# Will this change to a Trainium2 kernel pass its check?

The kernel runs 3 model parts in a row (eva02, sana, gemma270) on the 8 cores of one Trainium2 chip. It is written with Tile and Bass and kept as a source tree under src/, which a build step joins into one file. The check builds it, runs it in the instruction-level simulator with the race detector on, and compares the outputs with a reference. The source before the change passes.

## The change

~~~diff
--- a/src/common/consts.py
+++ b/src/common/consts.py
@@ -29,9 +29,8 @@
         s.dve.wait(s.dve, n)
         for p in (0, 64):
             s.dve.sig(nc.vector.memset(self.first[p:p + 1, :], 1.0))
-        s.uses(self.first)
     def cast(self, s, i):
         s.dve.wait_dma(self.landed[i], 16)
-        s.uses(self.full, self.half, self.small)
+        s.uses(self.full, self.half)
         return s.dve.sig(self.nc.vector.tensor_copy(self.half[:, i], self.full[:, i]))
 
--- a/src/eva02/attention.py
+++ b/src/eva02/attention.py
@@ -17,38 +17,36 @@
     pr.read[6], pr.read[7] = b[0:1], b[1:2]
     pr.scale((K, 0), a)
     pr.scale((Q, 0))
-    pr.part((V, 0), (0, 1), eight)
+    pr.part((K, 1), every, (0, 1, 2, 3, 4))
     pr.turn((K, 0))
     pr.turn((Q, 0))
-    pr.part((V, 0), (2, 3), (0, 1, 2))
+    pr.part((K, 1), every, (5, 6, 7))
     mx.pairs.read = {2: a, 0: pr.read[0] + pr.read[1]}
     for u in ((K, 0), (Q, 0)):
         s.pe.wait(*pr.turned[u])
     mx.unit(0, 0, 2)
-    pr.part((V, 0), (2, 3), (3, 4, 5, 6, 7))
+    pr.scale((K, 1), b)
+    pr.part((Q, 1), every, (0, 1, 2))
     mx.unit(1, 0, 0)
-    pr.part((K, 1), every, (0, 1, 2))
+    pr.part((Q, 1), every, (3, 4))
+    pr.turn((K, 1))
     mx.unit(2, 0, 2)
-    pr.part((K, 1), every, (3, 4, 5))
+    pr.part((Q, 1), every, (5, 6, 7))
+    env.stream.lift("start", s, s.pe, pr.last)
     mx.unit(3, 0, 0)
-    pr.part((K, 1), every, (6, 7))
-    pr.scale((K, 1), b)
-    pr.part((Q, 1), every, (0, 1, 2, 3))
-    pr.turn((K, 1))
-    pr.part((Q, 1), every, (4, 5))
+    pr.part((V, 0), (0, 1), eight)
     s.pe.wait(*pr.turned[K, 1])
     mx.unit(0, 1, 2)
-    pr.part((Q, 1), every, (6, 7))
-    env.stream.lift("start", s, s.pe, pr.last)
+    pr.scale((Q, 1))
+    pr.part((V, 0), (2, 3), eight)
     mx.unit(1, 1, 0)
-    pr.scale((Q, 1))
-    pr.part((V, 1), every, (0, 1, 2))
+    pr.part((V, 1), every, (0, 1))
+    pr.turn((Q, 1))
+    mx.unit(2, 1, 2)
+    pr.part((V, 1), every, (2, 3))
     pr.values(0, 6)
-    mx.unit(2, 1, 2)
-    pr.turn((Q, 1))
-    pr.part((V, 1), every, (3, 4))
     mx.unit(3, 1, 0)
-    pr.part((V, 1), every, (5, 6, 7))
+    pr.part((V, 1), every, (4, 5, 6, 7))
     mx.pairs.read[1] = pr.read[2]
     mx.pairs.read[3] = pr.read[6] + pr.read[7]
 def run(env, s, t):
--- a/src/eva02/layer.py
+++ b/src/eva02/layer.py
@@ -1,4 +1,7 @@
 from src.eva02 import attention, gate, hidden, mlp_in, own_norm
+def load(env, t):
+    with env.lanes.section("e_load") as s:
+        own_norm.load(env, s, t, lambda n: env.ins["eva02_" + n])
 def run(env, t, ex):
     section, g = env.lanes.section, lambda n: env.ins["eva02_" + n]
     with section("e_norm") as s:
--- a/src/eva02/own_norm.py
+++ b/src/eva02/own_norm.py
@@ -5,7 +5,20 @@
 from src.common.warm import spin
 from src.eva02.config import EPS, half
 from src.eva02.tables import expand
-def loads(env, s, t, g):
+def load(env, s, t, g):
+    nc, c = env.nc, env.consts
+    zero = s.pool.sig(nc.gpsimd.memset(t["m_row"][:], 0.0))
+    s.pool.sig(nc.gpsimd.memset(t["parts"][:], 0.0))
+    queues(env, s, t, g)
+    c.start(s)
+    s.pe.wait(s.dve, s.dve.n)
+    spin(nc, s, env.arena, 3, c.ones, t["m_row"][:, 0:512], 1, [(s.pool, zero)])
+    s.pool.wait_dma(env.sem("x3"), 16)
+    s.pool.sig(nc.gpsimd.memset(t["m_row"][0:1, 0:1], 0.0))
+    s.hold(s.pool, s.pool.n, t["parts"])
+    s.hold(s.pool, zero, t["m_row"])
+    s.reads(t["x4"], t["vrow"], t["angles"], t["x_own"], env.rows.tile, c.full, c.half, c.small, c.first)
+def queues(env, s, t, g):
     nc, c = env.nc, env.consts
     x = lambda i: nc.sync.dma_start(out=t["x4"][:, i], in_=g("x")[i * 128:i * 128 + 128, :]).then_inc(env.sem(f"x{i}"), 16)
     def row(at, n, name):
@@ -54,13 +67,8 @@
         return s.dve, s.dve.sig(self.nc.vector.tensor_scalar(out=out, in0=src, scalar1=m["mv"][:, 1:2], scalar2=m["rs"][:, 0:1], op0=ADD, op1=MULT))
 def run(env, s, t, g):
     nc, ar, c, x = env.nc, env.arena, env.consts, t["x4"]
-    loads(env, s, t, g)
-    c.start(s)
-    zero = s.pool.sig(nc.gpsimd.memset(t["m_row"][:], 0.0))
-    s.hold(s.pool, s.pool.sig(nc.gpsimd.memset(t["parts"][:], 0.0)), t["parts"])
     expand(env, s, t)
-    s.pe.wait(s.dve, s.dve.n)
-    warm = lambda n: spin(nc, s, ar, 3, c.ones, t["m_row"][:, 0:512], n, [(s.pool, zero)])
+    warm = lambda n: spin(nc, s, ar, 3, c.ones, t["m_row"][:, 0:512], n, [])
     norms = {i: RowNorm(env, s, f"e_a{i}", EPS) for i in (0, 2, 3)}
     norms[1] = ActNorm(env, s, "e_a1", EPS, x[:, 1], t["junk"][:])
     pe_read, act_read = {}, {}
@@ -94,14 +102,15 @@
     norms[1].finish()
     s.pe.wait(s.dve, c.cast(s, 0))
     chunk(2, 0)
+    columns(env, s, t)
     turn(0)
+    warm(2)
     chunk(2, 1)
     norms[2].finish()
     evacuate(0)
-    columns(env, s, t)
     gains(env, s, t, range(0, 4))
     turn(1)
-    warm(2)
+    warm(1)
     chunk(3, 0, 1)
     evacuate(1)
     norms[3].finish()
@@ -119,7 +128,7 @@
     added()
     c.cast(s, 1)
     nc.scalar.preload_act_table_set("natural_log_exp_and_others")
-    s.uses(t["m_row"], x, t["xh"], t["junk"], t["x_own"], env.rows.tile, t["angles"], t["vrow"])
+    s.uses(t["m_row"], x, t["xh"], t["junk"], t["angles"], t["vrow"])
 def columns(env, s, t):
     nc, ps = env.nc, env.arena.bank(6)[:, 0:16]
     s.pe.wait_dma(env.sem("vrow"), 32)
--- a/src/eva02/project.py
+++ b/src/eva02/project.py
@@ -1,7 +1,7 @@
 from src.common.ops import FN, MULT
 from src.eva02.config import half
 Q, K, V = 0, 1, 2
-BANK = {(K, 0): 0, (Q, 0): 1, (V, 0): 2, (K, 1): 3, (Q, 1): 2, (V, 1): 3}
+BANK = {(K, 0): 0, (Q, 0): 1, (K, 1): 2, (Q, 1): 3, (V, 0): 2, (V, 1): 3}
 TURN = {(K, 0): 6, (Q, 0): 7, (K, 1): 6, (Q, 1): 7}
 class Projections:
     def __init__(self, env, s, t, gained):
--- a/src/schedule.py
+++ b/src/schedule.py
@@ -42,6 +42,7 @@
     env.stream.then("h_mlp", lambda s: cache.load_values(env, s, t, 0))
     env.stream.then("stats", lambda s: cache.load_values(env, s, t, 1))
     y0, y1 = (Gathered(env, f"y{i}", t[n], w, outs[i]) for i, (n, w) in enumerate((("y", 1024), ("y1", 1152))))
+    eva02_layer.load(env, t)
     with exchange.opened(env.tc, t, [y0.rows, y1.rows]) as cc, env.tc.manual_schedule(engines={mybir.EngineType.Pool}):
         ex = exchange.Exchange(env.tc, cc)
         sana_layer.enter_section(env, t, ex, eva02_layer.run(env, t, ex))
~~~

## Review

The change moves the norm loads into a new section e_load before the exchange opens, and reorders the projections and PSUM banks. This look is to find how own_norm.py loads, warms and orders its engines before the change.

~~~text
$ cat -n src/eva02/own_norm.py | sed -n '1,80p'
1	import concourse.bass as bass
2	from src.common.linear import accumulate
3	from src.common.norm import RowNorm
4	from src.common.ops import ADD, FN, MULT
5	from src.common.warm import spin
6	from src.eva02.config import EPS, half
7	from src.eva02.tables import expand
8	def loads(env, s, t, g):
9	    nc, c = env.nc, env.consts
10	    x = lambda i: nc.sync.dma_start(out=t["x4"][:, i], in_=g("x")[i * 128:i * 128 + 128, :]).then_inc(env.sem(f"x{i}"), 16)
11	    def row(at, n, name):
12	        nc.scalar.dma_start(out=t["vrow"][:, at:at + n], in_=g(name)[:].unsqueeze(0)).then_inc(env.sem("vrow" + "2" * (at >= 2048)), 16)
13	    c.load(nc.scalar, 0)
14	    row(0, 1024, "g_a")
15	    row(1024, 1024, "b_a")
16	    for i, n in enumerate("qkv"):
17	        row(2048 + 128 * i, 128, f"b_{n}")
18	    nc.scalar.preload_act_table_set("abs_reciprocal_sqrt_and_small")
19	    for i in range(3):
20	        x(i)
21	    env.stream.pump(s, 1)
22	    x(3)
23	    env.stream.pump(s, 2)
24	    pid = nc.sync.partition_id()
25	    for i, n in enumerate(("cos", "sin")):
26	        for part in range(2):
27	            first = pid % 2 * 512 if part == 0 else 512 - pid % 2 * 512
28	            src = g(n)[bass.ds(first, 512), :].rearrange("(t p) c -> p t c", p=128)
29	            nc.sync.dma_start(out=t["angles"][:, i, part * 4:part * 4 + 4], in_=src).then_inc(env.sem(f"angles{i}"), 16)
30	    c.load(nc.sync, 1)
31	    nc.sync.dma_start(out=t["x_own"][:], in_=g("x")[bass.ds(pid // 2 * 128, 128), :]).then_inc(env.sem("x_own"), 16)
32	    env.vec_a.load(s, nc.sync, True)
33	    env.rows.load(nc.sync)
34	    env.vec_b.load(s, nc.sync, False)
35	class ActNorm:
36	    def __init__(self, env, s, site, eps, x, junk):
37	        self.nc, self.s, self.m, self.eps, self.x, self.junk = env.nc, s, env.norms[site], env.consts.eps[eps], x, junk
38	        self.width = x.shape[-1]
39	        s.uses(*self.m.values())
40	    def mean(self):
41	        mv = self.m["mv"]
42	        a = self.s.act.sig(self.nc.scalar.activation(out=self.junk, in_=self.x, func=FN.Identity, accum_out=mv[:, 0:1]))
43	        self.s.act.wait(self.s.act, a)
44	        self.minus = self.s.act.sig(self.nc.scalar.mul(mv[:, 1:2], mv[:, 0:1], -1.0 / self.width))
45	    def finish(self):
46	        nc, s, m = self.nc, self.s, self.m
47	        s.act.wait(s.act, self.minus)
48	        a = s.act.sig(nc.scalar.activation(out=self.junk, in_=self.x, func=FN.Square, bias=m["mv"][:, 1:2], scale=1.0, accum_out=m["st"][:, 0:1]))
49	        s.act.wait(s.act, a)
50	        self.ready = s.act.sig(nc.scalar.activation(out=m["rs"][:], in_=m["st"][:, 0:1], func=FN.Abs_reciprocal_sqrt, bias=self.eps, scale=1.0 / self.width))
51	    def apply(self, out, src):
52	        s, m = self.s, self.m
53	        s.dve.wait(s.act, self.ready)
54	        return s.dve, s.dve.sig(self.nc.vector.tensor_scalar(out=out, in0=src, scalar1=m["mv"][:, 1:2], scalar2=m["rs"][:, 0:1], op0=ADD, op1=MULT))
55	def run(env, s, t, g):
56	    nc, ar, c, x = env.nc, env.arena, env.consts, t["x4"]
57	    loads(env, s, t, g)
58	    c.start(s)
59	    zero = s.pool.sig(nc.gpsimd.memset(t["m_row"][:], 0.0))
60	    s.hold(s.pool, s.pool.sig(nc.gpsimd.memset(t["parts"][:], 0.0)), t["parts"])
61	    expand(env, s, t)
62	    s.pe.wait(s.dve, s.dve.n)
63	    warm = lambda n: spin(nc, s, ar, 3, c.ones, t["m_row"][:, 0:512], n, [(s.pool, zero)])
64	    norms = {i: RowNorm(env, s, f"e_a{i}", EPS) for i in (0, 2, 3)}
65	    norms[1] = ActNorm(env, s, "e_a1", EPS, x[:, 1], t["junk"][:])
66	    pe_read, act_read = {}, {}
67	    def chunk(i, *hs):
68	        s.dve.wait_dma(env.sem(f"x{i}"), 16)
69	        for h in hs:
70	            norms[i].chunk(x[:, i, half(h)])
71	    def turn(i):
72	        xh = t["xh"][:, i % 2]
73	        if i > 1:
74	            s.dve.wait(s.pe, pe_read[i - 2])
75	        s.pe.wait(*norms[i].apply(xh, x[:, i]))
76	        tiles = xh.rearrange("t (p k) -> t k p", k=8)
77	        for k in range(8):
78	            if i == 3 and k == 4:
79	                done = s.pe.sig(v)
80	                s.pe.wait(s.act, act_read[2])
~~~

Lines 55 to 63 show run() doing the loads, c.start, the two pool memsets, and defining the warm-up with its wait on zero. This look asks what the rest of run() does, where columns and the cast sit, and which tiles are declared at the end.

~~~text
$ cat -n src/eva02/own_norm.py | sed -n '80,159p'
80	                s.pe.wait(s.act, act_read[2])
81	            bank = ar.bank16(i - (i == 3 and k > 3))
82	            v = nc.tensor.transpose(bank[:, k * 128:k * 128 + 128], tiles[:, k], c.ident)
83	        pe_read[i] = s.pe.sig(v)
84	        return done if i == 3 else None
85	    def evacuate(i):
86	        s.act.wait(s.pe, pe_read[i])
87	        act_read[i] = s.act.sig(nc.scalar.copy(t[f"a{i // 2}"][:, i % 2].rearrange("p k c -> p (k c)"), ar.bank16(i)))
88	        if i == 1:
89	            s.hold(s.act, act_read[i], t["a0"], ar.pairs[0])
90	    s.act.wait_dma(env.sem("x1"), 16)
91	    norms[1].mean()
92	    chunk(0, 0, 1)
93	    norms[0].finish()
94	    norms[1].finish()
95	    s.pe.wait(s.dve, c.cast(s, 0))
96	    chunk(2, 0)
97	    turn(0)
98	    chunk(2, 1)
99	    norms[2].finish()
100	    evacuate(0)
101	    columns(env, s, t)
102	    gains(env, s, t, range(0, 4))
103	    turn(1)
104	    warm(2)
105	    chunk(3, 0, 1)
106	    evacuate(1)
107	    norms[3].finish()
108	    added = biases(env, s, t)
109	    turn(2)
110	    evacuate(2)
111	    first = turn(3)
112	    gains(env, s, t, range(4, 8))
113	    flat = t["a1"][:, 1].rearrange("p k c -> p (k c)")
114	    s.act.wait(s.pe, first)
115	    a = s.act.sig(nc.scalar.copy(flat[:, 0:512], ar.bank16(3)[:, 0:512]))
116	    s.dve.wait(s.pe, pe_read[3])
117	    d = s.dve.sig(nc.vector.tensor_copy(flat[:, 512:1024], ar.bank16(2)[:, 512:1024]))
118	    s.hold_all([(s.act, a), (s.dve, d)], t["a1"], ar.pairs[1])
119	    added()
120	    c.cast(s, 1)
121	    nc.scalar.preload_act_table_set("natural_log_exp_and_others")
122	    s.uses(t["m_row"], x, t["xh"], t["junk"], t["x_own"], env.rows.tile, t["angles"], t["vrow"])
123	def columns(env, s, t):
124	    nc, ps = env.nc, env.arena.bank(6)[:, 0:16]
125	    s.pe.wait_dma(env.sem("vrow"), 32)
126	    for i in range(2):
127	        row = t["vrow"][:, i * 1024:i * 1024 + 1024].rearrange("o (p k) -> o k p", k=8)
128	        for k in range(8):
129	            v = nc.tensor.matmul(ps[:, 8 * i + k:8 * i + k + 1], row[:, k], env.consts.ones[0:1, 0:1], start=True, stop=True)
130	    s.dve.wait(s.pe, s.pe.sig(v))
131	    env.gained = s.dve.sig(nc.vector.tensor_copy(t["gain"][:], ps[:, 0:8]))
132	    env.turned = s.dve.sig(nc.vector.tensor_copy(t["bias16"][:], ps[:, 8:16]))
133	def gains(env, s, t, ks):
134	    nc, w = env.nc, env.stream.peek(0)
135	    s.dve.wait(s.dve, env.gained)
136	    s.dve.wait_dma(*env.stream.landed(0))
137	    for k in ks:
138	        n = s.dve.sig(nc.vector.tensor_scalar(out=t["w_gain"][:, 0:2, k, :], in0=w[:, :, k, :], scalar1=t["gain"][:, k:k + 1], scalar2=None, op0=MULT))
139	    if k == 7:
140	        s.hold(s.dve, n, t["w_gain"], t["gain"], env.stream.slot(0))
141	def biases(env, s, t):
142	    nc, ar, loads = env.nc, env.arena, [env.stream.take(s) for _ in range(2)]
143	    s.pe.wait(s.dve, env.turned)
144	    s.pe.wait_dma(env.sem("vrow2"), 48)
145	    for i in range(3):
146	        w, out = loads[0][1][:, i] if i < 2 else loads[1][1], ar.bank(7)[:, i:i + 1]
147	        accumulate(nc, s, out, [(w[:, k, :], t["bias16"][:, k:k + 1]) for k in range(8)], last=False)
148	        v = nc.tensor.matmul(out, t["vrow"][:, 2048 + 128 * i:2176 + 128 * i], env.consts.ones[0:1, 0:1], start=False, stop=True)
149	    p = s.pe.sig(v)
150	    for load, _ in loads:
151	        env.stream.give(s, load, p)
152	    def added():
153	        s.dve.wait(s.pe, p)
154	        s.hold(s.dve, s.dve.sig(nc.vector.tensor_copy(t["bias"][:], ar.bank(7)[:, 0:3])), t["bias"], t["bias16"], ar.pairs[3])
155	    return added
156	def value_gains(env, s, t):
157	    nc, w = env.nc, env.stream.peek(1)
158	    s.dve.wait_dma(*env.stream.landed(1))
159	    for k in range(8):
~~~

Lines 80 to 155 show the end of run() declaring x_own and rows.tile by s.uses, and columns() writing bank 6. This look asks where in src/ section, reads and hold are defined.

~~~text
$ grep -rnE 'def (section|uses|reads|hold|hold_all|sig|wait|wait_dma|pump|lift|peek|take|give|landed|slot|then|spin)\(' src
src/common/rowbias.py:19:    def wait(self, s):
src/common/warm.py:1:def spin(nc, s, arena, bank, lhsT, rhs, n, ready):
src/common/stream.py:17:    def then(self, name, load):
src/common/stream.py:19:    def lift(self, name, s, lane, count):
src/common/stream.py:24:    def slot(self, n):
src/common/stream.py:36:    def pump(self, s, upto=None, after=None):
src/common/stream.py:54:    def peek(self, n):
src/common/stream.py:56:    def landed(self, n):
src/common/stream.py:58:    def take(self, s):
src/common/stream.py:64:    def give(self, s, n, count):
src/common/lanes.py:5:    def sig(self, inst):
src/common/lanes.py:9:    def wait(self, other, n):
src/common/lanes.py:13:    def wait_dma(self, sem, n):
src/common/lanes.py:21:    def hold(self, lane, n, *tensors):
src/common/lanes.py:23:    def hold_all(self, waits, *tensors):
src/common/lanes.py:26:    def uses(self, *tensors):
src/common/lanes.py:28:    def reads(self, *tensors):
src/common/lanes.py:46:    def section(self, name):
src/eva02/pairs.py:10:    def take(self):
~~~

The grep points to src/common/lanes.py for section, hold, uses and reads, and to stream.py for pump, lift and take. This look asks how the methods in lanes.py open a section, number the signals and declare tiles.

~~~text
$ cat -n src/common/lanes.py | sed -n '1,80p'
1	from contextlib import contextmanager
2	class Lane:
3	    def __init__(self, eng, sem):
4	        self.eng, self.sem, self.n, self.seen = eng, sem, 0, {}
5	    def sig(self, inst):
6	        inst.then_inc(self.sem, 1)
7	        self.n += 1
8	        return self.n
9	    def wait(self, other, n):
10	        if n > self.seen.get(id(other), 0):
11	            self.seen[id(other)] = n
12	            self.eng.wait_ge(other.sem, n)
13	    def wait_dma(self, sem, n):
14	        self.eng.wait_ge(sem, n)
15	class Section:
16	    def __init__(self, nc, sems):
17	        self.pe, self.act, self.dve, self.pool = (
18	            Lane(e, s) for e, s in zip((nc.tensor, nc.scalar, nc.vector, nc.gpsimd), sems)
19	        )
20	        self.done, self.all, self.read, self.late, self.norm_read = {}, [], [], [], {}
21	    def hold(self, lane, n, *tensors):
22	        self.done.setdefault((lane.sem, n), []).extend(t[:] for t in tensors)
23	    def hold_all(self, waits, *tensors):
24	        for w in waits:
25	            self.hold(*w, *tensors)
26	    def uses(self, *tensors):
27	        self.all.extend(tensors)
28	    def reads(self, *tensors):
29	        self.read.extend(tensors)
30	    def close(self):
31	        first = max(self.pe.n - 1, 1)
32	        for tensor, given in self.late:
33	            if not given():
34	                self.hold(self.pe, first, tensor)
35	        self.hold(self.dve, 1, *self.read)
36	        lanes = [x for x in (self.pe, self.act, self.dve, self.pool) if x.n]
37	        for x in lanes:
38	            self.hold(x, x.n, *self.all)
39	        return self.done
40	class Lanes:
41	    def __init__(self, tc):
42	        self.tc = tc
43	        self.sets = [[tc.alloc_semaphore(f"{e}{i}") for e in ("pe", "act", "dve", "pool")] for i in range(2)]
44	        self.turn = 0
45	    @contextmanager
46	    def section(self, name):
47	        s = Section(self.tc.nc, self.sets[self.turn])
48	        self.turn ^= 1
49	        done = {}
50	        with self.tc.tile_critical(name=name, done=done):
51	            yield s
52	            done.update(s.close())
~~~

This look asks how stream.py pumps, holds back and frees weight slots, since lift("start") moves and pump now runs inside the new section.

~~~text
$ cat -n src/common/stream.py | sed -n '1,80p'
1	from src.common.arena import BF16, SLOTS, SLOT
2	class Load:
3	    def __init__(self, shape, parts):
4	        self.shape, self.parts = shape, parts
5	class Stream:
6	    def __init__(self, tc, arena):
7	        self.nc, self.arena = tc.nc, arena
8	        self.filled = [tc.alloc_semaphore(f"filled{i}") for i in range(SLOTS)]
9	        self.level = [0] * SLOTS
10	        self.slots = [arena.place(f"slot{i}", [128, SLOT // 2], BF16, "ring", i * SLOT) for i in range(SLOTS)]
11	        self.fences, self.extras = {}, {}
12	        self.loads, self.issued, self.taken, self.credit, self.target = [], 0, 0, {}, {}
13	    def add(self, loads):
14	        self.loads += loads
15	    def fence(self, name):
16	        self.fences[name] = len(self.loads)
17	    def then(self, name, load):
18	        self.extras[name] = load
19	    def lift(self, name, s, lane, count):
20	        del self.fences[name]
21	        self.pump(s, after=(lane, count))
22	        if name in self.extras:
23	            self.extras[name](s)
24	    def slot(self, n):
25	        return self.slots[n % SLOTS]
26	    def view(self, n):
27	        shape = self.loads[n].shape
28	        size = 1
29	        for d in shape:
30	            size *= d
31	        flat = self.slot(n)[:, 0:size]
32	        if len(shape) == 1:
33	            return flat
34	        names = " ".join("abc"[:len(shape)])
35	        return flat.rearrange(f"p ({names}) -> p {names}", **dict(zip("abc", shape)))
36	    def pump(self, s, upto=None, after=None):
37	        if after:
38	            self.nc.sync.wait_ge(after[0].sem, after[1])
39	        while self.issued < min([upto or len(self.loads), len(self.loads), *self.fences.values()]):
40	            n = self.issued
41	            if n >= SLOTS:
42	                if n - SLOTS not in self.credit:
43	                    return
44	                lane, count = self.credit[n - SLOTS]
45	                if lane is not None:
46	                    self.nc.sync.wait_ge(lane.sem, count)
47	            view = self.view(n)
48	            for pick, src in self.loads[n].parts:
49	                self.nc.sync.dma_start(out=pick(view), in_=src).then_inc(self.filled[n % SLOTS], 16)
50	                self.level[n % SLOTS] += 16
51	            self.target[n] = self.level[n % SLOTS]
52	            s.hold(s.pe, max(s.pe.n, 1), self.slot(n))
53	            self.issued += 1
54	    def peek(self, n):
55	        return self.view(n)
56	    def landed(self, n):
57	        return self.filled[n % SLOTS], self.target[n]
58	    def take(self, s):
59	        n = self.taken
60	        self.taken += 1
61	        s.pe.wait_dma(self.filled[n % SLOTS], self.target[n])
62	        s.late.append((self.slot(n), lambda: n in self.credit))
63	        return n, self.view(n)
64	    def give(self, s, n, count):
65	        self.credit[n] = (s.pe, count)
66	        s.hold(s.pe, count, self.slot(n))
67	        self.pump(s)
68	    def settle(self):
69	        self.credit = {n: (None, 0) for n in self.credit}
70	def by_rows(src, k0, k1, pick=lambda v: v, cols=None, step=1):
71	    src = src[:, :] if cols is None else src[:, cols]
72	    out = []
73	    for k in range(k0, k1, step):
74	        n = min(step, k1 - k)
75	        part = src[k * 128:(k + n) * 128, :].rearrange("(k p) c -> p k c", k=n)
76	        out.append((lambda v, a=k - k0, b=k - k0 + n: pick(v)[:, a:b], part))
77	    return out
~~~

lanes.py shows reads held on the first dve signal and each section starting its lane counts at 0 on one of two semaphore sets; the new pool memset of m_row follows only the x3 wait. This look asks whether spin signals PE or declares m_row and bank 3.

~~~text
$ cat -n src/common/warm.py | sed -n '1,30p'
1	def spin(nc, s, arena, bank, lhsT, rhs, n, ready):
2	    for w in ready:
3	        s.pe.wait(*w)
4	    width = rhs.shape[-1]
5	    for _ in range(n):
6	        v = nc.tensor.matmul(arena.bank(bank)[:, 0:width], lhsT, rhs, start=True, stop=True)
7	    return s.pe.sig(v)
~~~

spin waits only for its ready list and signals PE. Sections open through tc.tile_critical with a done dictionary in lanes.py line 50, and docs may state how a critical section waits for its tiles. This look asks which pages in docs describe tile_critical and the done argument.

~~~text
$ grep -rnE 'tile_critical|done' docs
(library or docs, not printed)
~~~

The docs grep pointed to docs/trainium-docs/programming-models/02-tile.md lines 118 to 160 on critical sections and done. This look asks which engines wait at entry, and for which tiles and values.

~~~text
$ cat -n docs/trainium-docs/programming-models/02-tile.md | sed -n '114,166p'
(library or docs, not printed)
~~~

The Tile page lines 118 to 166 showed that, with done=, a body instruction waits for earlier work on its tensors, and that drains stay, with a warning, if a tensor written in the context is missing from done=. spin writes bank 3, which e_load does not list. The change also reorders the K, Q and V parts in attention.py and the PSUM banks. This look asks how attention.py stands before the change, including which waits precede each unit.

~~~text
$ cat -n src/eva02/attention.py | sed -n '1,80p'
1	from src.eva02.mixing import Mixing
2	from src.eva02.own_norm import value_gains
3	from src.eva02.pairs import Pairs
4	from src.eva02.project import K, Q, V, Projections
5	from src.eva02.scores import Maxima
6	from src.eva02.tables import tables
7	BEHIND = {1: [(4, 1)], 2: [(5, 0)], 3: [(5, 1), (6, 0)], 4: [(6, 1)], 5: [(7, 0)], 6: [(7, 1)]}
8	SCORES = {1: (0, 1), 9: (9, 10), 10: (), 11: (11, 12), 12: (), 13: (13, 14), 14: (), 16: ()}
9	PRODUCTS = {9: (8, 9), 10: (), 11: (10, 11), 12: (), 13: (12, 13), 14: (), 15: (14, 15), 16: ()}
10	def projections(env, s, t, pr, mx):
11	    every, eight = range(4), range(8)
12	    for i in (K, Q):
13	        pr.part((i, 0), (0, 1), eight)
14	    a, b = tables(env, s, t)
15	    for i in (K, Q):
16	        pr.part((i, 0), (2, 3), eight)
17	    pr.read[6], pr.read[7] = b[0:1], b[1:2]
18	    pr.scale((K, 0), a)
19	    pr.scale((Q, 0))
20	    pr.part((V, 0), (0, 1), eight)
21	    pr.turn((K, 0))
22	    pr.turn((Q, 0))
23	    pr.part((V, 0), (2, 3), (0, 1, 2))
24	    mx.pairs.read = {2: a, 0: pr.read[0] + pr.read[1]}
25	    for u in ((K, 0), (Q, 0)):
26	        s.pe.wait(*pr.turned[u])
27	    mx.unit(0, 0, 2)
28	    pr.part((V, 0), (2, 3), (3, 4, 5, 6, 7))
29	    mx.unit(1, 0, 0)
30	    pr.part((K, 1), every, (0, 1, 2))
31	    mx.unit(2, 0, 2)
32	    pr.part((K, 1), every, (3, 4, 5))
33	    mx.unit(3, 0, 0)
34	    pr.part((K, 1), every, (6, 7))
35	    pr.scale((K, 1), b)
36	    pr.part((Q, 1), every, (0, 1, 2, 3))
37	    pr.turn((K, 1))
38	    pr.part((Q, 1), every, (4, 5))
39	    s.pe.wait(*pr.turned[K, 1])
40	    mx.unit(0, 1, 2)
41	    pr.part((Q, 1), every, (6, 7))
42	    env.stream.lift("start", s, s.pe, pr.last)
43	    mx.unit(1, 1, 0)
44	    pr.scale((Q, 1))
45	    pr.part((V, 1), every, (0, 1, 2))
46	    pr.values(0, 6)
47	    mx.unit(2, 1, 2)
48	    pr.turn((Q, 1))
49	    pr.part((V, 1), every, (3, 4))
50	    mx.unit(3, 1, 0)
51	    pr.part((V, 1), every, (5, 6, 7))
52	    mx.pairs.read[1] = pr.read[2]
53	    mx.pairs.read[3] = pr.read[6] + pr.read[7]
54	def run(env, s, t):
55	    pairs = Pairs(s)
56	    pr = Projections(env, s, t, value_gains(env, s, t))
57	    mx, mix = Maxima(env, s, t, pairs), Mixing(env, s, t, pairs)
58	    projections(env, s, t, pr, mx)
59	    mx.prepare(0)
60	    mix.dots(0, 2)
61	    ahead = pairs.free(3)
62	    s.pe.wait(*pr.turned[Q, 1])
63	    p = mx.scores(4, 0, ahead)
64	    pr.values(1, 3)
65	    rows = mx.rows(0, 1)
66	    pairs.read[1] = rows + pr.read[3]
67	    mix.dots(1, 0)
68	    mx.reduce(4, 0, ahead, p)
69	    pairs.rotate((1, 0, 3))
70	    for n in range(1, 17):
71	        if n in (1, 8):
72	            if n == 8:
73	                mix.dots(n)
74	            for w in rows:
75	                s.pe.wait(*w)
76	        for m in SCORES.get(n, (n,)):
77	            mix.scores(m)
78	        for i, half in BEHIND.get(n, ()):
79	            pair = pairs.take()
80	            mx.reduce(i, half, pair, mx.scores(i, half, pair))
~~~

project.py line 4 sets BANK, which the change rewrites so that K1 and V0 share bank 2 and Q1 and V1 share bank 3. This look asks what part, scale, turn and values wait for before reusing a bank.

~~~text
$ cat -n src/eva02/project.py | sed -n '1,80p'
1	from src.common.ops import FN, MULT
2	from src.eva02.config import half
3	Q, K, V = 0, 1, 2
4	BANK = {(K, 0): 0, (Q, 0): 1, (V, 0): 2, (K, 1): 3, (Q, 1): 2, (V, 1): 3}
5	TURN = {(K, 0): 6, (Q, 0): 7, (K, 1): 6, (Q, 1): 7}
6	class Projections:
7	    def __init__(self, env, s, t, gained):
8	        self.env, self.s, self.t, self.gained = env, s, t, gained
9	        self.nc, self.ar, self.c = env.nc, env.arena, env.consts
10	        self.raw, self.scaled, self.rotated, self.turned, self.read = {}, {}, {}, {}, {}
11	        self.w = t["w_gain"]
12	    def part(self, u, tiles, ks):
13	        s, (i, ch) = self.s, u
14	        if tiles[0] == ks[0] == 0:
15	            for w in self.read.get(BANK[u], ()):
16	                s.pe.wait(*w)
17	        if i == V:
18	            s.pe.wait(s.dve, self.gained)
19	        first, end = tiles[0], tiles[-1] + 1
20	        out = self.ar.bank(BANK[u]).rearrange("p (j c) -> p j c", j=4)[:, first:end]
21	        src = self.t["b"][:, first:end] if ch else self.t[f"a{first // 2}"]
22	        for k in ks:
23	            v = self.nc.tensor.matmul(out, self.w[:, i, k, :], src[:, :, k, :], start=first == k == 0, stop=end == 4 and k == 7)
24	        if end == 4 and k == 7:
25	            self._raw(u, v)
26	    def _raw(self, u, last):
27	        nc, s, (i, ch) = self.nc, self.s, u
28	        self.last = s.pe.sig(last)
29	        s.act.wait(s.pe, self.last)
30	        out = self.t["raw"][:, i, half(ch)]
31	        self.raw[u] = s.act.sig(nc.scalar.activation(out=out, in_=self.ar.bank(BANK[u]), func=FN.Identity, bias=self.t["bias"][:, i:i + 1], scale=1.0))
32	        self.read[BANK[u]] = [(s.act, self.raw[u])]
33	    def scale(self, u, ready=()):
34	        nc, s, t, (i, ch), b = self.nc, self.s, self.t, u, len(self.scaled) % 2
35	        for x in ready:
36	            s.dve.wait(*x)
37	        s.dve.wait(s.act, self.raw[u])
38	        if b in self.rotated:
39	            s.dve.wait(s.pe, self.rotated[b])
40	        raw = t["raw"][:, i, half(ch)].unsqueeze(1).to_broadcast([128, 2, 512])
41	        self.scaled[u] = b, s.dve.sig(nc.vector.tensor_tensor(out=t["turn"][:, b], in0=raw, in1=t["trig"][:, :, half(ch)], op=MULT))
42	    def turn(self, u):
43	        nc, s, (i, ch), bank, (b, ready) = self.nc, self.s, u, TURN[u], self.scaled[u]
44	        for w in self.read.get(bank, ()):
45	            s.pe.wait(*w)
46	        s.pe.wait(s.dve, ready)
47	        for j, m in enumerate((self.c.ident, self.c.rot)):
48	            v = nc.tensor.matmul(self.ar.bank(bank), m, self.t["turn"][:, b, j], start=j == 0, stop=j == 1)
49	        self.rotated[b] = s.pe.sig(v)
50	        s.act.wait(s.pe, self.rotated[b])
51	        self.turned[u] = (s.act, s.act.sig(nc.scalar.copy(self.t["qk"][:, i, half(ch)], self.ar.bank(bank))))
52	        self.read[bank] = [self.turned[u]]
53	    def values(self, ch, bank):
54	        nc, s, t = self.nc, self.s, self.t
55	        s.pe.wait(s.act, self.raw[V, ch])
56	        for w in self.read.get(bank, ()):
57	            s.pe.wait(*w)
58	        for j in range(4):
59	            col = ch * 512 + j * 128
60	            v = nc.tensor.transpose(self.ar.bank16(bank)[:, j * 128:j * 128 + 128], t["raw"][:, V, col:col + 128], self.c.ident)
61	        p = s.pe.sig(v)
62	        s.act.wait(s.pe, p)
63	        out = t["val"][:, ch * 4:ch * 4 + 4].rearrange("p a b -> p (a b)")
64	        self.read[bank] = [(s.act, s.act.sig(nc.scalar.copy(out, self.ar.bank16(bank)[:, 0:512])))]
~~~

project.py showed bank reuse guarded by self.read and turn of K0 ordering PE behind DVE. The reordered units use PSUM pairs. This look asks what unit, rows and prepare in scores.py wait for.

~~~text
$ cat -n src/eva02/scores.py | sed -n '1,60p'
1	from src.common.ops import MAX, MIN, X
2	from src.eva02.config import half as columns
3	ROWS = [slice(0, 64), slice(64, 128)]
4	class Maxima:
5	    def __init__(self, env, s, t, pairs):
6	        self.s, self.t, self.nc, self.ar, self.c, self.pairs = s, t, env.nc, env.arena, env.consts, pairs
7	    def scores(self, i, half, pair):
8	        qk, banks = self.t["qk"], self.ar.pairs[pair]
9	        for h in range(2):
10	            r = ROWS[h]
11	            v = self.nc.tensor.matmul(banks[:, columns(h)], qk[r, 0, i * 128:i * 128 + 128], qk[r, 1, columns(half)], start=True, stop=True)
12	        return self.s.pe.sig(v)
13	    def reduce(self, i, half, pair, p):
14	        s = self.s
15	        s.dve.wait(s.pe, p)
16	        n = s.dve.sig(self.nc.vector.tensor_reduce(out=self.t["max_part"][:, i, half], in_=self.ar.pairs[pair][:].rearrange("p (h c) -> p h c", h=2), axis=X, op=MAX, negate=True))
17	        self.pairs.read[pair] = [(s.dve, n)]
18	    def unit(self, i, half, pair):
19	        self.reduce(i, half, pair, self.scores(i, half, self.pairs.free(pair)))
20	    def prepare(self, ch):
21	        nc, s, t = self.nc, self.s, self.t
22	        i4 = slice(ch * 4, ch * 4 + 4)
23	        s.dve.wait(s.dve, s.dve.n)
24	        out = t["max_neg"][:, :, i4].rearrange("p h i -> p i h")
25	        self.ready = s.dve.sig(nc.vector.tensor_tensor(out=out, in0=t["max_part"][:, i4, 0], in1=t["max_part"][:, i4, 1], op=MIN))
26	    def rows(self, ch, pair):
27	        nc, s, t = self.nc, self.s, self.t
28	        self.pairs.free(pair)
29	        s.pe.wait(s.dve, self.ready)
30	        ps = self.ar.bank(2 * pair)
31	        for h in range(2):
32	            for j in range(4):
33	                v = nc.tensor.matmul(ps[h * 64:h * 64 + 1, j * 128:j * 128 + 128], t["max_neg"][:, h, ch * 4 + j:ch * 4 + j + 1], self.c.ident, start=True, stop=True)
34	        p = s.pe.sig(v)
35	        c5 = columns(ch)
36	        s.dve.wait(s.pe, p)
37	        s.act.wait(s.pe, p)
38	        n = s.dve.sig(nc.vector.tensor_copy(t["m_row"][0:1, c5], ps[0:1, :]))
39	        a = s.act.sig(nc.scalar.copy(t["m_row"][64:65, c5], ps[64:65, :]))
40	        self.pairs.read[pair] = [(s.dve, n), (s.act, a)]
41	        return self.pairs.read[pair]
~~~

Two memsets of m_row on the pool lane and the PE reads by spin are the strongest suspect so far. The remaining order to settle is whether any pool instruction in e_load waits on PE after the spin. This look asks which lines of src/ make the pool lane wait.

~~~text
$ grep -rnE 'pool\.wait|gpsimd\.wait|pool\.sig|s\.pool' src
src/sana/enter.py:80:    s.pool.wait(s.pe, last[-1])
src/sana/enter.py:81:    s.pool.sig(nc.gpsimd.memset(t["vv"][:, :, :, 32:33], 1.0))
src/sana/enter.py:82:    s.pool.sig(nc.gpsimd.memset(t["bd"][:], 0.0))
src/sana/enter.py:104:    s.hold(s.pool, s.pool.sig(env.nc.gpsimd.memset(t["state"][64:128, 132:165], 0.0)), t["state"])
src/sana/attend.py:17:            s.pool.wait(s.pe, p)
src/gemma270/hand.py:15:    n = s.pool.sig(nc.gpsimd.tensor_scalar(out=one, in0=one, scalar1=1.0, scalar2=None, op0=ADD))
src/gemma270/hand.py:16:    mul = lambda out, a, b, k=1.0: s.pool.sig(nc.gpsimd.tensor_scalar(out=out, in0=a, scalar1=b, scalar2=k, op0=MULT, op1=MULT))
src/gemma270/hand.py:17:    s.pool.wait(s.pool, n)
src/gemma270/hand.py:27:        s.pool.sig(nc.gpsimd.tensor_scalar(out=t["mask"][:, 4 * b:4 * b + 4], in0=col, scalar1=MASK, scalar2=-MASK, op0=MULT, op1=ADD))
src/gemma270/hand.py:28:    n = s.pool.sig(nc.gpsimd.memset(t["k_new"][:], 0.0))
src/eva02/tables.py:5:        s.pool.wait_dma(env.sem(f"angles{i}"), 32)
src/eva02/tables.py:7:        env.expanded.append(s.pool.sig(nc.gpsimd.tensor_copy(out, t["angles"][:, i].unsqueeze(3).to_broadcast([128, 8, 32, 2]))))
src/eva02/tables.py:8:    s.hold(s.pool, env.expanded[1], t["expand"])
src/eva02/own_norm.py:59:    zero = s.pool.sig(nc.gpsimd.memset(t["m_row"][:], 0.0))
src/eva02/own_norm.py:60:    s.hold(s.pool, s.pool.sig(nc.gpsimd.memset(t["parts"][:], 0.0)), t["parts"])
src/eva02/own_norm.py:63:    warm = lambda n: spin(nc, s, ar, 3, c.ones, t["m_row"][:, 0:512], n, [(s.pool, zero)])
~~~

The grep over src/ showed before the change two memsets and the expand wait on angles in the eva02 pool lane, and no wait on PE there. What does the check report for the new pool write of m_row beside the PE read?

## Verdict

1. The change moves loads, c.start and the memsets into e_load, adds a spin there, adds a second pool memset of m_row[0:1, 0:1] after the x3 wait, and reorders the projections.
2. Projections: part() waits on self.read of its bank (project.py 14-16), and V0 after K1 and V1 after Q1 meet that test. scale waits on rotated (38-39); unit frees its pair (scores.py 19); the wait on turned[K, 1] stays. Closed.
3. The earlier lift: turn(K0) makes PE wait on DVE work issued after value_gains, so pr.last still covers the read of slot 1. Closed.
4. Bank 3 is written by spin but not listed in e_load; drains likely stay. Open, but likely only slower.
5. m_row: before, one memset preceded own_norm.py's spin of m_row, by the wait on (pool, zero). Now spin reads m_row[:, 0:512] on PE after that wait, and pool writes [0:1, 0:1] after x3 alone. Pool does not wait on PE, and x3 is queued on sync without PE. Tile puts no waits between two instructions of the same body. e_norm's spins also read it, and done lists m_row at zero, a count that pool reaches before that write.
6. This weighs most: an unordered read and write of the same bytes, although the value is the same.

Forecast: data race.

## The check

~~~text
tile_stack_eva02_sana_gemma270.py: 48 modules, 2161 lines
E   concourse.bass_interp.WorkerRaceCondition: Worker process crashed during simulation: 1 (exit code 1), 2 (exit code 1), 3 (exit code 1), 4 (exit code 1), 5 (exit code 1), 6 (exit code 1), 7 (exit code 1), 8 (exit code 1)
E   Worker 1 raised bass_rust.RaceCondition: Single-core race (core 0)
E   WRITE(timed_kernel/m_row_180) without proper synchronization with prior op READ(timed_kernel/m_row_180) which is PE instruction #1, but this WRITE is only synchronized with PE instructions through #0.
E   Prior Instruction I-310 :  PE Matmult wait:S[Pool_sequencer_88]>=1 out=[dt.float32@pair1_set+512:[[1024, 128], [1, 512]]] in=[dt.bfloat16@timed_kernel/m_row_180_set:[[1024, 128], [1, 512]], dt.bfloat16@timed_kernel/tables_b_109_set+256:[[384, 128], [1, 128]]] start_tensor_calc=True stop_tensor_calc=True tile_size=(128, 128) tile_position=(0, 0)  update:S[pe0]++1 layer=timed_kernel
E   Current Instruction I-312 :  PL Memset wait:S[x3]>=16 out=[dt.bfloat16@timed_kernel/m_row_180_set:[[1024, 1], [1, 1]]] mode=Const constant=0  update:S[pool0]++1 layer=timed_kernel
E   Prior READ AP: PhysicalAccessPattern(ap=[[1024, 128], [1, 512]], offset=0, dtype=dt.bfloat16, dynamic_ap_info=None, memref='timed_kernel/m_row_180', memsetref='timed_kernel/m_row_180_set', shape_register=None, bass_ap=None)
E   Current WRITE AP: PhysicalAccessPattern(ap=[[1024, 1], [1, 1]], offset=0, dtype=dt.bfloat16, dynamic_ap_info=None, memref='timed_kernel/m_row_180', memsetref='timed_kernel/m_row_180_set', shape_register=None, bass_ap=None)
E   Shadow view of prior READ:17
E   Shadow view of current WRITE:28
E   Prior Instruction Traceback:
E     File "test_sim_stack_eva02_sana_gemma270.py", line 1161, in test_tile_stack_eva02_sana_gemma270
E       _rtest()
E     File "test_sim_stack_eva02_sana_gemma270.py", line 867, in test_tile_stack_eva02_sana_gemma270
E       _ret = tile_stack_eva02_sana_gemma270_kernel(tc, ins, outs)
E     File "src/main.py:17, in tile_stack_eva02_sana_gemma270_kernel
E       schedule__run(common_env__Env(tc, common_arena__Arena(tc.nc, ctx), ins), outs)
E     File "src/schedule.py:45, in schedule__run
E       eva02_layer__load(env, t)
E     File "src/eva02/layer.py:4, in eva02_layer__load
E       eva02_own_norm__load(env, s, t, lambda n: env.ins["eva02_" + n])
E     File "src/eva02/own_norm.py:15, in eva02_own_norm__load
E       common_warm__spin(nc, s, env.arena, 3, c.ones, t["m_row"][:, 0:512], 1, [(s.pool, zero)])
E     File "src/common/warm.py:6, in common_warm__spin
E       v = nc.tensor.matmul(arena.bank(bank)[:, 0:width], lhsT, rhs, start=True, stop=True)
E   Current Instruction Traceback:
E     File "test_sim_stack_eva02_sana_gemma270.py", line 1161, in test_tile_stack_eva02_sana_gemma270
E       _rtest()
E     File "test_sim_stack_eva02_sana_gemma270.py", line 867, in test_tile_stack_eva02_sana_gemma270
E       _ret = tile_stack_eva02_sana_gemma270_kernel(tc, ins, outs)
E     File "src/main.py:17, in tile_stack_eva02_sana_gemma270_kernel
E       schedule__run(common_env__Env(tc, common_arena__Arena(tc.nc, ctx), ins), outs)
E     File "src/schedule.py:45, in schedule__run
E       eva02_layer__load(env, t)
E     File "src/eva02/layer.py:4, in eva02_layer__load
E       eva02_own_norm__load(env, s, t, lambda n: env.ins["eva02_" + n])
E     File "src/eva02/own_norm.py:17, in eva02_own_norm__load
E       s.pool.sig(nc.gpsimd.memset(t["m_row"][0:1, 0:1], 0.0))
E   caused by RuntimeError: in instruction I-312: OpDebugInfo(OpDebugInfoData { op_name: None, tensorizer_id: None, filename: Some("tile_stack_eva02_sana_gemma270.py"), lineno: Some(517), bass_funcname: Some("eva02_own_norm__load"), kernel_name: Some("test_tile_stack_eva02_sana_gemma270:timed_kernel"), 
E   (The other workers' errors are in this exception's `raised`, and on stderr.)
1 failed
~~~

## Finding the cause

The check reported pool memset I-312 of m_row, gated by x3, unordered after PE matmul I-310. This look asks whether check.log also carries drain warnings for e_load or e_norm.

~~~text
$ grep -rnE '[Ww]arn|drain|done=|I-31[0-9]' check.log
1:WARNING: tile_critical section (traced at src/common/lanes.py:50) still waits and drains, because done= leaves out pair1
18:RuntimeError: in instruction I-312: OpDebugInfo(OpDebugInfoData { op_name: None, tensorizer_id: None, filename: Some("tile_stack_eva02_sana_gemma270.py"), lineno: Some(517), bass_funcname: Some("eva02_own_norm__load"), kernel_name: Some("test_tile_stack_eva02_sana_gemma270:timed_ke
80:RuntimeError: in instruction I-312: OpDebugInfo(OpDebugInfoData { op_name: None, tensorizer_id: None, filename: Some("tile_stack_eva02_sana_gemma270.py"), lineno: Some(517), bass_funcname: Some("eva02_own_norm__load"), kernel_name: Some("test_tile_stack_eva02_sana_gemma270:timed_ke
142:RuntimeError: in instruction I-312: OpDebugInfo(OpDebugInfoData { op_name: None, tensorizer_id: None, filename: Some("tile_stack_eva02_sana_gemma270.py"), lineno: Some(517), bass_funcname: Some("eva02_own_norm__load"), kernel_name: Some("test_tile_stack_eva02_sana_gemma270:timed_k
204:RuntimeError: in instruction I-312: OpDebugInfo(OpDebugInfoData { op_name: None, tensorizer_id: None, filename: Some("tile_stack_eva02_sana_gemma270.py"), lineno: Some(517), bass_funcname: Some("eva02_own_norm__load"), kernel_name: Some("test_tile_stack_eva02_sana_gemma270:timed_k
266:RuntimeError: in instruction I-312: OpDebugInfo(OpDebugInfoData { op_name: None, tensorizer_id: None, filename: Some("tile_stack_eva02_sana_gemma270.py"), lineno: Some(517), bass_funcname: Some("eva02_own_norm__load"), kernel_name: Some("test_tile_stack_eva02_sana_gemma270:timed_k
328:RuntimeError: in instruction I-312: OpDebugInfo(OpDebugInfoData { op_name: None, tensorizer_id: None, filename: Some("tile_stack_eva02_sana_gemma270.py"), lineno: Some(517), bass_funcname: Some("eva02_own_norm__load"), kernel_name: Some("test_tile_stack_eva02_sana_gemma270:timed_k
390:RuntimeError: in instruction I-312: OpDebugInfo(OpDebugInfoData { op_name: None, tensorizer_id: None, filename: Some("tile_stack_eva02_sana_gemma270.py"), lineno: Some(517), bass_funcname: Some("eva02_own_norm__load"), kernel_name: Some("test_tile_stack_eva02_sana_gemma270:timed_k
452:RuntimeError: in instruction I-312: OpDebugInfo(OpDebugInfoData { op_name: None, tensorizer_id: None, filename: Some("tile_stack_eva02_sana_gemma270.py"), lineno: Some(517), bass_funcname: Some("eva02_own_norm__load"), kernel_name: Some("test_tile_stack_eva02_sana_gemma270:timed_k
[cut]
~~~

A cure could let the late memset write parts, which pool already writes. This look asks what the GpSimd page says, near line 145 of 04-gpsimd-engine.md, of two dependent pool instructions in a row.

~~~text
$ grep -rnE 'unwaited pair|run_kernel|in order|same engine|back-to-back|self-wait|overlap' docs/trainium-docs/engines/04-gpsimd-engine.md
(library or docs, not printed)
~~~

The race lies on m_row, so the late pool memset could take another target or a wait on PE. This look asks which lines of src/ after the change touch m_row, parts or the names load and queues in own_norm.py.

~~~text
$ grep -rnE 'm_row|"parts"|x3|zero|def (load|queues|run)' src/eva02/own_norm.py
8:def load(env, s, t, g):
10:    zero = s.pool.sig(nc.gpsimd.memset(t["m_row"][:], 0.0))
11:    s.pool.sig(nc.gpsimd.memset(t["parts"][:], 0.0))
15:    spin(nc, s, env.arena, 3, c.ones, t["m_row"][:, 0:512], 1, [(s.pool, zero)])
16:    s.pool.wait_dma(env.sem("x3"), 16)
17:    s.pool.sig(nc.gpsimd.memset(t["m_row"][0:1, 0:1], 0.0))
18:    s.hold(s.pool, s.pool.n, t["parts"])
19:    s.hold(s.pool, zero, t["m_row"])
21:def queues(env, s, t, g):
68:def run(env, s, t, g):
71:    warm = lambda n: spin(nc, s, ar, 3, c.ones, t["m_row"][:, 0:512], n, [])
131:    s.uses(t["m_row"], x, t["xh"], t["junk"], t["angles"], t["vrow"])
~~~

check.log names I-312, and one warning says the section still drains because done leaves out pair1; own_norm.py lines 10 to 19 show the late memset on m_row. Does moving the late write to parts, behind the earlier pool memset, remove the race?

The race detector names pool memset I-312, own_norm.py line 17, as a write of m_row not ordered after PE matmul I-310, the spin of line 15, which reads m_row[:, 0:512]. PE waits for the zeroing of line 10, but nothing makes pool wait for PE: line 16 gates it on x3 alone. Tile puts no waits between two instructions of one section's body. Before the change one memset of m_row preceded own_norm.py's spin of it. The new line 17 likely exists to give pool a signal after x3, so that parts, held at s.pool.n in line 18, is released only then. Its target is likely arbitrary, and m_row is read by PE. Writing one element of parts, which pool has already zeroed, keeps the delayed signal, with a wait on that memset, and leaves the memset of line 10 as the only write of m_row in e_load.

~~~diff
--- a/src/eva02/own_norm.py
+++ b/src/eva02/own_norm.py
@@ -14,7 +14,8 @@
     s.pe.wait(s.dve, s.dve.n)
     spin(nc, s, env.arena, 3, c.ones, t["m_row"][:, 0:512], 1, [(s.pool, zero)])
     s.pool.wait_dma(env.sem("x3"), 16)
-    s.pool.sig(nc.gpsimd.memset(t["m_row"][0:1, 0:1], 0.0))
+    s.pool.wait(s.pool, s.pool.n)
+    s.pool.sig(nc.gpsimd.memset(t["parts"][0:1, 0, 0:1], 0.0))
     s.hold(s.pool, s.pool.n, t["parts"])
     s.hold(s.pool, zero, t["m_row"])
     s.reads(t["x4"], t["vrow"], t["angles"], t["x_own"], env.rows.tile, c.full, c.half, c.small, c.first)
~~~

The reported race on m_row should be gone, since pool writes it once, before PE reads it. The check likely passes. The warning about pair1 should remain, because spin still writes bank 3 unlisted; the drain likely costs time but not order.

~~~text
tile_stack_eva02_sana_gemma270.py: 48 modules, 2162 lines
Relative error of output 0 in the simulator: 4.937e-03
Relative error of output 1 in the simulator: 4.374e-03
Relative error of output 2 in the simulator: 5.852e-03
1 passed
~~~

## Why

In src/eva02/own_norm.py, e_load's spin on PE reads m_row[:, 0:512] after waiting for pool's zeroing memset. The change put a second pool memset, of m_row[0:1, 0:1], behind the x3 wait alone. By docs/trainium-docs/programming-models/02-tile.md, Tile adds no waits between the instructions of a tile_critical body, and this body had no wait of pool on PE. The race detector named that write (I-312) as unsynchronized with the matmul's read (I-310). The run that passed sent the late write to parts and added a pool wait on pool's own count; the runs do not show whether that added wait was needed.

In these runs, a pool zeroing of m_row that PE waited for before spinning held, while a further pool write of m_row after the spin, with no wait of pool on PE, failed.

Read before the verdict: src/eva02/own_norm.py:1-80, src/eva02/own_norm.py:80-159, src/common/lanes.py:1-80, src/common/stream.py:1-80, src/common/warm.py:1-30, docs/trainium-docs/programming-models/02-tile.md:114-166, src/eva02/attention.py:1-80, src/eva02/project.py:1-80, src/eva02/scores.py:1-60.
